# Will this change to a Trainium2 kernel pass its check?

The kernel runs 3 model parts in a row (gptneo, yuan, nllbd) on the 8 cores of one Trainium2 chip. It is written with Tile and Bass and kept as a source tree under src/, which a build step joins into one file. The check builds it, runs it in the instruction-level simulator with the race detector on, and compares the outputs with a reference. The source before the change passes.

## The change

~~~diff
--- a/src/common/exchange.py
+++ b/src/common/exchange.py
@@ -19,14 +19,18 @@
         self.env = env
     def __enter__(self):
         self.rx = {n: self.env.sbuf("rx_" + n, s, F32 if n in WORDS else BF16) for n, s in BUFFERS.items()}
+        self.prx = [self.env.arena._sbuf.tile([16, 8, 2], BF16, name=f"prx{i}", tag=f"prx{i}", offset=207 * 1024 + 704 + 32 * i) for i in range(3)]
         self.cm = self.env.tc.collective(
-            replica_groups=[list(range(CORES))], shared_outs=[t[:] for t in self.rx.values()], sems=len(self.rx)
+            replica_groups=[list(range(CORES))], shared_outs=[t[:] for t in self.rx.values()] + [t[:] for t in self.prx], sems=len(self.rx) + 3
         )
         self.cc = self.cm.__enter__()
         self.sem = dict(zip(self.rx, self.cc.sems))
         return self
     def __exit__(self, *exc):
         return self.cm.__exit__(*exc)
+    def probe(self, i, src):
+        inc = self.cc.remote_dma_broadcast_einops(self.prx[i][:], src[:], remote_sem=self.cc.sems[len(self.rx) + i], repeat=GATHER)
+        self.cc.wait_inc(self.cc.sems[len(self.rx) + i], inc, acquire=[self.prx[i][:]])
     def _send(self, name, src, **how):
         dst = self.rx[name]
         inc = self.cc.remote_dma_broadcast_einops(dst[:], src, remote_sem=self.sem[name], **how)
--- a/src/common/layout.py
+++ b/src/common/layout.py
@@ -1,7 +1,7 @@
 K = 1024
 STAGES = (
     "load", "norm", "up", "down", "keys0", "sum0", "keys1", "qkv", "rope", "keys2", "probs", "values", "part", "memory", "sum1",
-    "ln1", "self", "selfmix", "crossfold", "ln2", "cross", "crossmix", "crossout", "ln3", "mlp", "mlpout", "final",
+    "ln1", "self", "selfproj", "selfmix", "crossfold", "ln2", "cross", "crossmix", "crossout", "ln3", "mlp", "mlpout", "final",
 )
 BUFFERS = {
     **{f"g_up{i}": (8 * K * i, 8 * K, "load", "up") for i in range(4)},
@@ -33,15 +33,15 @@
     "mix_t": (125 * K + 512, 512, "values", "part"),
     "yo_part0": (32 * K, 2 * K, "part", "sum1"),
     "yo_part1": (34 * K, 2 * K, "part", "ln1"),
-    "w_o3": (64 * K, 16 * K, "part", "selfmix"),
+    "w_o3": (64 * K, 16 * K, "values", "selfmix"),
     "w_co3": (80 * K, 16 * K, "part", "crossmix"),
     "w_up3": (96 * K, 8 * K, "part", "mlp"),
     "w_down3": (104 * K, 8 * K, "part", "mlp"),
     **{f"w_att3_{i}": (136 * K + 2 * K * i, 2 * K, "probs", "cross") for i in range(6)},
-    "mem": (112 * K, 6 * K, "values", "memory"),
-    "mem_t": (118 * K, 6 * K, "memory", "ln1"),
-    "kc_t": (124 * K, 768, "ln1", "cross"),
-    "vc": (124 * K + 768, 768, "ln1", "crossmix"),
+    "mem": (112 * K, 6 * K, "ln1", "crossfold"),
+    "mem_t": (118 * K, 6 * K, "crossfold", "ln2"),
+    "kc_t": (124 * K, 768, "ln2", "cross"),
+    "vc": (124 * K + 768, 768, "ln2", "crossmix"),
     "rows3": (152 * K, 6 * K, "probs", "final"),
     "xn3": (0, 2 * K, "self", "mlp"),
     "h3": (2 * K, 2 * K, "self", "mlp"),
@@ -59,7 +59,7 @@
     "wf3_0": (160 * K, 2 * K, "values", "self"),
     "wf3_1": (162 * K, 2 * K, "values", "self"),
     "wf3_2": (164 * K, 2 * K, "values", "self"),
-    "wf3_3": (166 * K, 2 * K, "crossfold", "cross"),
+    "wf3_3": (166 * K, 2 * K, "ln2", "cross"),
     "wf3_up": (40 * K, 8 * K, "crossout", "mlp"),
     "x_blk": (203 * K, 512, "load", "sum0"),
     "y0_blk": (203 * K + 512, 512, "sum0", "qkv"),
@@ -125,8 +125,8 @@
     "yo1": (5, 1, "part", "part"),
     "yo2": (6, 1, "part", "part"),
     "yo3": (7, 1, "part", "part"),
-    "mem_t0": (0, 1, "memory", "memory"),
-    "mem_t1": (1, 1, "memory", "memory"),
+    "mem_t0": (0, 1, "crossfold", "crossfold"),
+    "mem_t1": (1, 1, "crossfold", "crossfold"),
     "mem_t2": (4, 1, "memory", "memory"),
     "kc": (5, 1, "ln2", "cross"),
     "vc": (2, 1, "ln2", "cross"),
@@ -137,19 +137,19 @@
     "fold_qkv": (2, 1, "ln1", "ln1"),
     "x3_t0": (0, 1, "self", "self"),
     "x3_t1": (1, 1, "self", "self"),
-    "q3": (2, 1, "self", "self"),
-    "k3": (3, 1, "self", "self"),
-    "v3": (4, 1, "self", "self"),
+    "q3": (2, 1, "selfproj", "selfproj"),
+    "k3": (3, 1, "selfproj", "selfproj"),
+    "v3": (4, 1, "selfproj", "selfproj"),
     "s3_0": (0, 1, "selfmix", "selfmix"),
     "s3_1": (1, 1, "selfmix", "selfmix"),
     "p3_t": (2, 1, "selfmix", "selfmix"),
     "mix3": (3, 1, "selfmix", "selfmix"),
-    "fold_cq": (0, 1, "crossfold", "crossfold"),
-    "mem_t0": (0, 1, "memory", "memory"),
-    "mem_t1": (1, 1, "memory", "memory"),
-    "mem_t2": (2, 1, "memory", "memory"),
-    "kc": (0, 1, "ln1", "ln1"),
-    "vc": (1, 1, "ln1", "ln1"),
+    "fold_cq": (3, 1, "ln2", "ln2"),
+    "mem_t0": (0, 1, "crossfold", "crossfold"),
+    "mem_t1": (1, 1, "crossfold", "crossfold"),
+    "mem_t2": (2, 1, "crossfold", "crossfold"),
+    "kc": (0, 1, "ln2", "ln2"),
+    "vc": (1, 1, "ln2", "ln2"),
     "c_t0": (2, 1, "cross", "cross"),
     "c_t1": (3, 1, "cross", "cross"),
     "cq": (4, 1, "cross", "cross"),
@@ -167,9 +167,9 @@
     "part3_1": (0, 1, "mlpout", "mlpout"),
     "blk3": (1, 1, "final", "final"),
     "warm_qkv": (1, 1, "keys1", "keys1"),
-    "warm_ln1": (4, 1, "ln1", "ln1"),
+    "warm_ln1": (4, 1, "ln1", "self"),
+    "warm_part": (1, 1, "part", "part"),
     "warm_mix": (4, 1, "crossfold", "crossfold"),
-    "warm_ln2": (4, 1, "ln2", "ln2"),
     "warm_csoft": (1, 1, "crossmix", "crossmix"),
     "warm_cmix": (1, 1, "crossout", "crossout"),
     "warm_ln3": (4, 1, "ln3", "ln3"),
--- a/src/common/stream.py
+++ b/src/common/stream.py
@@ -1,4 +1,4 @@
-RING = 3
+RING = 8
 SHORT = 1024
 class Stream:
     def __init__(self, tc):
--- a/src/nllbd/weights.py
+++ b/src/nllbd/weights.py
@@ -22,13 +22,12 @@
     env.w_att = [env.sbuf(f"w_att3_{i}", [P, KT, P]) for i in range(len(ATT))]
     _attention(env, "w_q", "w_k", "w_v")
 def first(env):
+    env.w_o3 = _full(env, "w_o", "w_o3")
+def second(env, arrived):
+    env.stream.hold(arrived)
     env.mem = env.sbuf("mem", [P, RT, D])
     env.stream.load(env.mem, env.ins["nllbd_mem"][:, :].rearrange("(r p) d -> p r d", p=P))
-    _attention(env, "w_ck", "w_cv")
-def second(env, arrived):
-    env.stream.hold(arrived)
-    env.w_o3 = _full(env, "w_o", "w_o3")
-    _attention(env, "w_cq")
+    _attention(env, "w_ck", "w_cv", "w_cq")
 def third(env, arrived):
     env.stream.hold(arrived)
     env.w_co3 = _full(env, "w_co", "w_co3")
--- a/src/schedule.py
+++ b/src/schedule.py
@@ -1,4 +1,5 @@
 from src.common import consts, exchange
+from src.common.env import BF16
 from src.common.warm import prepare, warm
 from src.gptneo import combine, down, prologue, up
 from src.nllbd import cross, final, memory, mlp, selfattn
@@ -6,6 +7,10 @@
 from src.yuan import keys, outproj, probs, qkv, scores, values
 def run(env):
     with env.tc.manual_schedule(), exchange.Exchange(env) as xch:
+        pr = [env.arena._sbuf.tile([16, 2], BF16, name=f"pr{i}", tag=f"pr{i}", offset=207 * 1024 + 544 + 32 * i) for i in range(3)]
+        pj = env.arena._sbuf.tile([16, 8, 2], BF16, name="pj", tag="pj", offset=207 * 1024 + 544 + 96)
+        env.nc.gpsimd.memset(pr[0][:], 0.0)
+        xch.probe(0, pr[0])
         k = consts.loads(env)
         cache = keys.Keys(env, k)
         vals = values.Values(env, k)
@@ -17,12 +22,17 @@
         consts.build(env, k)
         prepare(env, k)
         h = prologue.norm(env, k)
+        for i, t in ((1, env.x[1]), (2, env.w_up[3])):
+            env.nc.gpsimd.tensor_copy(out=pr[i][:], in_=t[0:16, 0:2] if i == 1 else t[0:16, 0, 0:2])
+            xch.probe(i, pr[i])
         k.vecs1.finish(k)
         consts.trig(env, k)
         hid = up.run(env, k, h)
         part = down.run(env, hid)
         for c in (3, 4):
             cache.load(c)
+        for i in range(3):
+            env.nc.vector.tensor_copy(out=pj[:], in_=xch.prx[i][:])
         parts = combine.send(env, xch, part)
         for c in range(3):
             cache.turn(c)
@@ -59,30 +69,31 @@
         sent0 = outproj.partial(env, xch, mix, 0)
         part1 = outproj.partial_sums(env, mix, 1)
         k.vecs3.finish(k)
-        mem = memory.turn(env, k)
+        warm(env, k, "warm_part", 4)
         y1, stats = outproj.total(env, k, xch, sent0, 0)
         selfattn.fold_biases(env, k)
-        memory.keys_values(env, k, mem)
-        warm(env, k, "warm_ln1", 10)
+        warm(env, k, "warm_ln1", 12)
         nllbd_weights.second(env, xch.rx["yuan_y0"])
         h = selfattn.norm(env, k, y1, stats)
         sent1 = outproj.send(xch, part1, 1)
+        warm(env, k, "warm_ln1", 1)
         res, heads = selfattn.run(env, k, xch, y1, h)
-        cross.fold(env, k)
-        warm(env, k, "warm_mix", 13)
+        warm(env, k, "warm_mix", 2)
+        mem = memory.turn(env, k)
         nllbd_weights.third(env, heads)
         selfattn.finish(env, k, res, heads)
-        warm(env, k, "warm_ln2", 8)
+        memory.keys_values(env, k, mem)
+        cross.fold(env, k)
         heads = cross.run(env, k, xch, res, mem)
         nllbd_weights.fourth(env, heads)
         mlp.fold(env, k)
         y1b, _ = outproj.total(env, k, xch, sent1, 1)
         for y, at in ((y1, 0), (y1b, 1024)):
             env.stream.store(env.outs[1][:, at : at + 1024].rearrange("p (r f) -> p r f", f=128), y)
-        warm(env, k, "warm_cmix", 9)
+        warm(env, k, "warm_cmix", 3)
         cross.finish(env, k, res, heads)
-        warm(env, k, "warm_ln3", 7)
+        warm(env, k, "warm_ln3", 9)
         part = mlp.run(env, k, res)
-        warm(env, k, "warm_last", 10)
+        warm(env, k, "warm_last", 5)
         final.run(env, k, xch, part)
 
~~~

## Review

The diff raises RING from 3 to 8 in src/common/stream.py and moves weight loads between hold points. What does RING size, and which queue, slot or wait does Stream build from it in load, hold and store?

~~~text
$ cat -n src/common/stream.py | sed -n '1,60p'
1	RING = 3
2	SHORT = 1024
3	class Stream:
4	    def __init__(self, tc):
5	        self.tc, self.nc = tc, tc.nc
6	        self.sems = [tc.alloc_semaphore(f"stream{i}") for i in range(RING)]
7	        self.count = 0
8	        self.groups = 0
9	    def load(self, tile, src, dst=None, longest=None):
10	        self.loads(tile, [(tile[:] if dst is None else dst, src)], longest)
11	    def loads(self, tile, pairs, longest=None):
12	        sem = self.sems[self.count % RING]
13	        self.count += 1
14	        with self.tc.tile_critical(name=f"load{self.count}", done={(sem, 16 * len(pairs)): [tile[:]]}):
15	            for dst, src in pairs:
16	                self.nc.sync.dma_start(out=dst, in_=src, max_dma_last_dim=longest).then_inc(sem, 16)
17	    def hold(self, tile):
18	        self.nc.sync.keepalive_nop([self.nc.sync.lower_ap(tile[:])])
19	    def group(self, tile, pairs, engine):
20	        sem = self.tc.alloc_semaphore(f"small{self.groups}")
21	        self.groups += 1
22	        with self.tc.tile_critical(name=f"small{self.groups}", done={(sem, 16 * len(pairs)): [tile[:]]}):
23	            for dst, src in pairs:
24	                engine.dma_start(out=dst, in_=src).then_inc(sem, 16)
25	    def store(self, dst, src):
26	        return self.nc.sync.dma_start(out=dst, in_=src)
~~~

RING sizes the list of semaphores that loads share by count modulo RING; load and loads issue on nc.sync, group issues on the engine passed to it with a semaphore of its own, and hold puts a nop on nc.sync. The diff edits SBUF rows in src/common/layout.py. Which entries share bytes with mem, mem_t, kc_t, vc, w_o3 and the probe offsets from 207 * 1024 + 544?

~~~text
$ cat -n src/common/layout.py | sed -n '1,80p'
1	K = 1024
2	STAGES = (
3	    "load", "norm", "up", "down", "keys0", "sum0", "keys1", "qkv", "rope", "keys2", "probs", "values", "part", "memory", "sum1",
4	    "ln1", "self", "selfmix", "crossfold", "ln2", "cross", "crossmix", "crossout", "ln3", "mlp", "mlpout", "final",
5	)
6	BUFFERS = {
7	    **{f"g_up{i}": (8 * K * i, 8 * K, "load", "up") for i in range(4)},
8	    **{f"g_down{i}": (32 * K + 8 * K * i, 8 * K, "load", "down") for i in range(4)},
9	    "x0": (104 * K, 2 * K, "load", "norm"),
10	    "x1": (106 * K, 2 * K, "load", "norm"),
11	    "xn": (108 * K, 4 * K, "norm", "norm"),
12	    "h": (112 * K, 4 * K, "norm", "up"),
13	    "hid": (116 * K, 2 * K, "up", "down"),
14	    "part": (118 * K, 4 * K, "down", "sum0"),
15	    **{f"w_{n}": (128 * K + 8 * K * i, 8 * K, "load", "qkv") for i, n in enumerate("qkv")},
16	    "y0_t": (112 * K, 4 * K, "qkv", "qkv"),
17	    "sq_junk": (116 * K, 4 * K, "qkv", "qkv"),
18	    "qk_s": (136 * K, 2 * K, "rope", "keys2"),
19	    "qk_cos": (138 * K, 2 * K, "rope", "keys2"),
20	    "qk_sin": (140 * K, 2 * K, "rope", "keys2"),
21	    "qk_rot": (142 * K, 2 * K, "rope", "keys2"),
22	    **{f"k_raw{i}": (152 * K + 8 * K * i, 8 * K, "load", "keys0") for i in range(3)},
23	    **{f"k_raw{i}": (56 * K - 8 * K * (i - 3), 8 * K, "keys0", "keys1") for i in (3, 4)},
24	    **{f"k_raw{i}": (152 * K + 8 * K * (i - 5), 8 * K, "sum0", "keys2") for i in (5, 6, 7)},
25	    **{f"k_t{i}": (64 * K + 8 * K * i, 8 * K, "keys0" if i < 5 else "keys1" if i < 6 else "keys2", "keys2") for i in range(8)},
26	    "s_t": (112 * K, 1 * K, "probs", "probs"),
27	    "p": (113 * K, 1 * K, "probs", "probs"),
28	    "spread": (148 * K, 4 * K, "rope", "probs"),
29	    "p_blk": (118 * K, 4 * K, "probs", "values"),
30	    "zeros": (205 * K + 544, 1 * K, "load", "final"),
31	    **{f"v_raw{i}": (8 * K * i, 8 * K, "qkv", "values") for i in range(8)},
32	    "w_o": (128 * K, 8 * K, "keys2", "sum1"),
33	    "mix_t": (125 * K + 512, 512, "values", "part"),
34	    "yo_part0": (32 * K, 2 * K, "part", "sum1"),
35	    "yo_part1": (34 * K, 2 * K, "part", "ln1"),
36	    "w_o3": (64 * K, 16 * K, "part", "selfmix"),
37	    "w_co3": (80 * K, 16 * K, "part", "crossmix"),
38	    "w_up3": (96 * K, 8 * K, "part", "mlp"),
39	    "w_down3": (104 * K, 8 * K, "part", "mlp"),
40	    **{f"w_att3_{i}": (136 * K + 2 * K * i, 2 * K, "probs", "cross") for i in range(6)},
41	    "mem": (112 * K, 6 * K, "values", "memory"),
42	    "mem_t": (118 * K, 6 * K, "memory", "ln1"),
43	    "kc_t": (124 * K, 768, "ln1", "cross"),
44	    "vc": (124 * K + 768, 768, "ln1", "crossmix"),
45	    "rows3": (152 * K, 6 * K, "probs", "final"),
46	    "xn3": (0, 2 * K, "self", "mlp"),
47	    "h3": (2 * K, 2 * K, "self", "mlp"),
48	    "q3_t": (4 * K, 256, "self", "cross"),
49	    "k3_t": (4 * K + 256, 256, "self", "self"),
50	    "v3": (4 * K + 512, 256, "self", "selfmix"),
51	    "mix3": (4 * K + 768, 256, "selfmix", "crossmix"),
52	    "p3": (5 * K, 3 * K, "self", "crossmix"),
53	    "pn3": (8 * K, 1536, "self", "crossmix"),
54	    "pt3": (10 * K, 1536, "selfmix", "crossmix"),
55	    "hid3": (12 * K, 1 * K, "mlp", "mlp"),
56	    "part3": (13 * K, 2 * K, "mlp", "final"),
57	    "blk3": (15 * K, 256, "final", "final"),
58	    "res_b": (16 * K, 2 * K, "mlp", "mlp"),
59	    "wf3_0": (160 * K, 2 * K, "values", "self"),
60	    "wf3_1": (162 * K, 2 * K, "values", "self"),
61	    "wf3_2": (164 * K, 2 * K, "values", "self"),
62	    "wf3_3": (166 * K, 2 * K, "crossfold", "cross"),
63	    "wf3_up": (40 * K, 8 * K, "crossout", "mlp"),
64	    "x_blk": (203 * K, 512, "load", "sum0"),
65	    "y0_blk": (203 * K + 512, 512, "sum0", "qkv"),
66	    "y0_own": (203 * K, 512, "qkv", "crossout"),
67	    "y1_blk0": (204 * K, 288, "sum1", "sum1"),
68	    "y1_blk1": (204 * K + 288, 256, "sum1", "crossout"),
69	    "v_new": (206 * K + 544, 1 * K, "qkv", "probs"),
70	    "q_bf": (144 * K, 512, "rope", "keys2"),
71	    "q_t": (204 * K + 544, 512, "qkv", "keys2"),
72	    "pv_new": (122 * K, 512, "probs", "values"),
73	    "dot_junk": (144 * K + 512, 512, "rope", "keys2"),
74	    "stat": (205 * K + 32, 256, "load", "final"),
75	    "rx_gptneo_parts": (176 * K, 4 * K, "load", "final"),
76	    "rx_gptneo_y": (180 * K, 4 * K, "load", "final"),
77	    "rx_yuan_parts0": (184 * K, 2 * K, "load", "final"),
78	    "rx_yuan_y0": (186 * K, 2 * K + 192, "load", "final"),
79	    "rx_yuan_parts1": (188 * K + 256, 2 * K, "load", "final"),
80	    "rx_yuan_y1": (190 * K + 256, 2 * K, "load", "final"),
~~~

Lines 36-44 show mem at 112 K, mem_t at 118 K, kc_t at 124 K, vc at 124 K + 768 and w_o3 at 64 K, where k_t0 and k_t1 (line 25) end at keys2; v_new (line 69) ends at 207 K + 544, where the probe tiles begin. From the same file: what lies above 203 K further on, and which PSUM banks do the changed rows mem_t0, kc, vc and fold_cq share?

~~~text
$ cat -n src/common/layout.py | sed -n '80,159p'
80	    "rx_yuan_y1": (190 * K + 256, 2 * K, "load", "final"),
81	    "rx_nllbd_self": (192 * K + 256, 2 * K, "load", "final"),
82	    "rx_nllbd_cross": (194 * K + 256, 2 * K, "load", "final"),
83	    "rx_nllbd_parts": (196 * K + 256, 2 * K, "load", "final"),
84	    "rx_nllbd_y": (198 * K + 256, 2 * K, "load", "final"),
85	    "ident": (200 * K + 256, 256, "load", "final"),
86	    "ident_f": (200 * K + 512, 512, "load", "final"),
87	    "ident_8": (205 * K + 288, 256, "load", "final"),
88	    "ones": (201 * K, 256, "load", "final"),
89	    "ones_8": (201 * K + 256, 256, "load", "final"),
90	    "causal": (201 * K + 512, 256, "load", "final"),
91	    "place": (201 * K + 768, 32, "load", "probs"),
92	    "vecs1": (201 * K + 800, 32, "load", "up"),
93	    "vecs3": (201 * K + 832, 64, "load", "final"),
94	    "gains": (202 * K, 192, "load", "final"),
95	    "gains3": (202 * K + 192, 192, "load", "final"),
96	    "trig": (202 * K + 384, 512, "load", "rope"),
97	    "row_down": (122 * K, 512, "load", "sum0"),
98	    "vec_rows1": (122 * K + 512, 256, "load", "load"),
99	    "gains_b": (122 * K + 768, 96, "load", "load"),
100	    "trig_b": (123 * K, 256, "load", "load"),
101	    "vec_rows3": (158 * K, 256, "probs", "part"),
102	    "gains3_b": (158 * K + 256, 96, "probs", "crossout"),
103	}
104	BANKS = {
105	    "vec_t1": (2, 1, "load", "load"),
106	    "trig_t": (3, 1, "load", "load"),
107	    "vec_t3": (0, 1, "part", "part"),
108	    "x_t0": (0, 1, "norm", "norm"),
109	    "x_t1": (1, 1, "norm", "norm"),
110	    "up0": (2, 1, "up", "up"),
111	    "up1": (3, 1, "up", "up"),
112	    **{f"down{i}": (4 + i, 1, "down", "down") for i in range(4)},
113	    **{f"k_t{i}": (4 + i, 1, "keys0", "keys2") for i in range(4)},
114	    "y0": (0, 1, "sum0", "sum0"),
115	    "h_t0": (0, 1, "qkv", "qkv"),
116	    "h_t1": (1, 1, "qkv", "qkv"),
117	    "qk": (2, 1, "qkv", "rope"),
118	    "v": (3, 1, "qkv", "keys2"),
119	    "q_t": (0, 1, "rope", "rope"),
120	    "s_t": (0, 1, "keys2", "probs"),
121	    "s": (1, 1, "probs", "probs"),
122	    **{f"p_t{i}": ((2, 5, 6, 7)[i], 1, "probs", "probs") for i in range(4)},
123	    "mix": (3, 1, "values", "part"),
124	    "yo0": (4, 1, "part", "part"),
125	    "yo1": (5, 1, "part", "part"),
126	    "yo2": (6, 1, "part", "part"),
127	    "yo3": (7, 1, "part", "part"),
128	    "mem_t0": (0, 1, "memory", "memory"),
129	    "mem_t1": (1, 1, "memory", "memory"),
130	    "mem_t2": (4, 1, "memory", "memory"),
131	    "kc": (5, 1, "ln2", "cross"),
132	    "vc": (2, 1, "ln2", "cross"),
133	    "y1": (3, 1, "sum1", "sum1"),
134	    "res0": (6, 1, "self", "mlp"),
135	    "res1": (7, 1, "self", "mlp"),
136	    "res2": (5, 1, "self", "mlp"),
137	    "fold_qkv": (2, 1, "ln1", "ln1"),
138	    "x3_t0": (0, 1, "self", "self"),
139	    "x3_t1": (1, 1, "self", "self"),
140	    "q3": (2, 1, "self", "self"),
141	    "k3": (3, 1, "self", "self"),
142	    "v3": (4, 1, "self", "self"),
143	    "s3_0": (0, 1, "selfmix", "selfmix"),
144	    "s3_1": (1, 1, "selfmix", "selfmix"),
145	    "p3_t": (2, 1, "selfmix", "selfmix"),
146	    "mix3": (3, 1, "selfmix", "selfmix"),
147	    "fold_cq": (0, 1, "crossfold", "crossfold"),
148	    "mem_t0": (0, 1, "memory", "memory"),
149	    "mem_t1": (1, 1, "memory", "memory"),
150	    "mem_t2": (2, 1, "memory", "memory"),
151	    "kc": (0, 1, "ln1", "ln1"),
152	    "vc": (1, 1, "ln1", "ln1"),
153	    "c_t0": (2, 1, "cross", "cross"),
154	    "c_t1": (3, 1, "cross", "cross"),
155	    "cq": (4, 1, "cross", "cross"),
156	    "cs_0": (2, 1, "crossmix", "crossmix"),
157	    "cs_1": (3, 1, "crossmix", "crossmix"),
158	    "cp_t": (4, 1, "crossmix", "crossmix"),
159	    "cmix": (0, 1, "crossmix", "crossmix"),
~~~

Lines 128-152 repeat mem_t0, kc and vc, so in Python the later rows count; fold_cq moves to bank 3 and warm_ln1 keeps bank 4 with v3 there at selfproj. The highest named row is v_new, ending where the probes begin. Where are arena, _sbuf, STAGES and BANKS used?

~~~text
$ grep -rnE 'arena|_sbuf|STAGES|BANKS|BUFFERS|manual_schedule|release|alloc_semaphore' src
src/schedule.py:8:    with env.tc.manual_schedule(), exchange.Exchange(env) as xch:
src/common/arena.py:1:from src.common.layout import BANKS, BUFFERS, STAGES
src/common/arena.py:5:    order = {s: i for i, s in enumerate(STAGES)}
src/common/arena.py:6:    rows = [("sbuf", n, *r) for n, r in BUFFERS.items()] + [("psum", n, *r) for n, r in BANKS.items()]
src/common/arena.py:16:        self._sbuf = stack.enter_context(tc.sbuf_pool(name="arena", bufs=1))
src/common/arena.py:19:        at, size = BUFFERS[name][:2]
src/common/arena.py:24:        return self._sbuf.tile(list(shape), dtype, name=name, tag=name, offset=at)
src/common/arena.py:26:        bank = BANKS[name][0]
src/common/stream.py:6:        self.sems = [tc.alloc_semaphore(f"stream{i}") for i in range(RING)]
src/common/stream.py:20:        sem = self.tc.alloc_semaphore(f"small{self.groups}")
src/common/layout.py:2:STAGES = (
src/common/layout.py:6:BUFFERS = {
src/common/layout.py:104:BANKS = {
src/common/env.py:3:from src.common.arena import Arena
src/common/env.py:17:        self.arena = Arena(self.tc, self.stack)
src/common/env.py:23:        return self.arena.sbuf(name, shape, dtype)
src/common/env.py:25:        return self.arena.psum(name, shape, dtype)
src/common/exchange.py:2:BUFFERS = {
src/common/exchange.py:21:        self.rx = {n: self.env.sbuf("rx_" + n, s, F32 if n in WORDS else BF16) for n, s in BUFFERS.items()}
src/build.py:3:The modules import each other as usual, by full path: "from src.common.arena import place", "from src.common import arena".
~~~

The grep shows arena.py placing each SBUF tile at its fixed offset with tag equal to name in one bufs=1 pool, and the rows of BUFFERS and BANKS joined into one list at line 6; it does not show what orders two tiles there. The diff moves memory.turn and memory.keys_values behind selfattn.run. Which engines, tiles and banks do they use, and which does each read?

~~~text
$ cat -n src/nllbd/memory.py | sed -n '1,60p'
1	from src.common.env import BF16, P
2	from src.common.turn import copy, scale_shift
3	from src.nllbd.config import KT, MEM, RT
4	class Memory:
5	    pass
6	def turn(env, k):
7	    out = Memory()
8	    out.turned = env.sbuf("mem_t", [P, KT, MEM])
9	    for r in range(RT):
10	        bank = env.psum(f"mem_t{r}", [P, KT, P], BF16)
11	        cols = env.mem[:, r, :].rearrange("t (p j) -> t j p", j=KT)
12	        for j in range(KT):
13	            env.nc.tensor.transpose(bank[:, j, :], cols[:, j, :], k.ident[:])
14	        copy(env, r, out.turned[:, :, r * P : (r + 1) * P], bank[:])
15	    return out
16	def keys_values(env, k, mem):
17	    nc = env.nc
18	    kc, vc = env.psum("kc", [P, MEM]), env.psum("vc", [P, RT, P])
19	    for j in range(KT):
20	        nc.tensor.matmul(kc[:], env.w_att[4][:, j, :], mem.turned[:, j, :], start=j == 0, stop=j == KT - 1)
21	    mem.k_t = env.sbuf("kc_t", [P, MEM])
22	    scale_shift(env, 1, mem.k_t[:], kc[:], None, k.vecs3["nllbd_b_ck"])
23	    for r in range(RT):
24	        for j in range(KT):
25	            nc.tensor.matmul(
26	                vc[:, r, :], mem.turned[:, j, r * P : (r + 1) * P], env.w_att[5][:, j, :], start=j == 0, stop=j == KT - 1
27	            )
28	    mem.v = env.sbuf("vc", [P, RT, P])
29	    nc.vector.tensor_copy(out=mem.v[:], in_=vc[:])
~~~

memory.turn reads env.mem on the tensor engine into banks mem_t0 to mem_t2; keys_values reads env.w_att[4] and env.w_att[5] and writes kc and vc. The diff rewrites first and second in src/nllbd/weights.py. Which loads does each stage issue behind each hold?

~~~text
$ cat -n src/nllbd/weights.py | sed -n '1,60p'
1	from src.common.consts import Gains, Vectors
2	from src.common.env import P
3	from src.nllbd.config import ATT, D, GAINS, HID, KT, MT, RT, VECS
4	def _rows(env, name):
5	    return env.ins["nllbd_" + name][:, :].rearrange("(p j) n -> p j n", p=P)
6	def _attention(env, *names):
7	    for name in names:
8	        i = ATT.index(name)
9	        env.stream.load(env.w_att[i], _rows(env, name))
10	def _full(env, name, tile):
11	    t = env.sbuf(tile, [P, KT, D])
12	    env.stream.load(t, env.ins["nllbd_" + name][:, :].rearrange("(r p) n -> p r n", p=P))
13	    return t
14	def small(env, k):
15	    sync, row = env.nc.sync, lambda name: env.ins["nllbd_" + name][:].rearrange("(o n) -> o n", o=1)
16	    k.gains3 = Gains(env, "gains3", [("nllbd_" + n, KT) for n in GAINS], sync)
17	    k.vecs3 = Vectors(env, "vecs3", [("nllbd_" + n, width) for n, width in VECS], sync)
18	    k.rows3 = env.sbuf("rows3", [1, 3, D])
19	    env.stream.group(k.rows3, [(k.rows3[:, i, :], row(n)) for i, n in enumerate(("b_o", "b_co", "b_down"))], sync)
20	def early(env, k):
21	    small(env, k)
22	    env.w_att = [env.sbuf(f"w_att3_{i}", [P, KT, P]) for i in range(len(ATT))]
23	    _attention(env, "w_q", "w_k", "w_v")
24	def first(env):
25	    env.mem = env.sbuf("mem", [P, RT, D])
26	    env.stream.load(env.mem, env.ins["nllbd_mem"][:, :].rearrange("(r p) d -> p r d", p=P))
27	    _attention(env, "w_ck", "w_cv")
28	def second(env, arrived):
29	    env.stream.hold(arrived)
30	    env.w_o3 = _full(env, "w_o", "w_o3")
31	    _attention(env, "w_cq")
32	def third(env, arrived):
33	    env.stream.hold(arrived)
34	    env.w_co3 = _full(env, "w_co", "w_co3")
35	    env.w_up3 = env.sbuf("w_up3", [P, KT, HID])
36	    env.stream.load(env.w_up3, _rows(env, "w_up"))
37	def fourth(env, arrived):
38	    env.stream.hold(arrived)
39	    env.w_down3 = env.sbuf("w_down3", [P, MT, D])
40	    env.stream.load(env.w_down3, env.ins["nllbd_w_down"][:, :].rearrange("(m p) n -> p m n", p=P))
~~~

The previous printed lines left open where each stage of weights is called. The diff changes src/schedule.py around second, memory.turn and the probes; the call of first stands in no hunk. In what order do the unchanged calls between the hunks stand, and which of them precede nllbd_weights.first and the stage values?

~~~text
$ cat -n src/schedule.py | sed -n '1,80p'
1	from src.common import consts, exchange
2	from src.common.warm import prepare, warm
3	from src.gptneo import combine, down, prologue, up
4	from src.nllbd import cross, final, memory, mlp, selfattn
5	from src.nllbd import weights as nllbd_weights
6	from src.yuan import keys, outproj, probs, qkv, scores, values
7	def run(env):
8	    with env.tc.manual_schedule(), exchange.Exchange(env) as xch:
9	        k = consts.loads(env)
10	        cache = keys.Keys(env, k)
11	        vals = values.Values(env, k)
12	        prologue.loads(env)
13	        for c in range(3):
14	            cache.load(c)
15	        qkv.loads(env)
16	        consts.own_columns(env, k)
17	        consts.build(env, k)
18	        prepare(env, k)
19	        h = prologue.norm(env, k)
20	        k.vecs1.finish(k)
21	        consts.trig(env, k)
22	        hid = up.run(env, k, h)
23	        part = down.run(env, hid)
24	        for c in (3, 4):
25	            cache.load(c)
26	        parts = combine.send(env, xch, part)
27	        for c in range(3):
28	            cache.turn(c)
29	        for c in (5, 6, 7):
30	            cache.load(c)
31	        y0 = combine.total(env, k, xch, parts)
32	        for c in (3, 4):
33	            cache.turn(c)
34	        for c in range(6):
35	            vals.load(c)
36	        warm(env, k, "warm_qkv", 12)
37	        q = qkv.project(env, k, y0)
38	        qkv.scale(env, k, q)
39	        cache.turn(5)
40	        qkv.turn(env, k, q)
41	        for c in (6, 7):
42	            cache.turn(c)
43	        qkv.operand(env, k, q)
44	        outproj.own_columns(env, y0)
45	        probs.prepare(env, k)
46	        env.stream.store(env.outs[0][:, :], y0[:].rearrange("p r f -> p (r f)"))
47	        s_t = scores.begin(env)
48	        for c in range(8):
49	            scores.chunk(env, q, cache, s_t, c)
50	        p = probs.run(env, k, q, s_t)
51	        nllbd_weights.early(env, k)
52	        outproj.loads(env)
53	        for c in (6, 7):
54	            vals.load(c)
55	        nllbd_weights.first(env)
56	        k.gains3.finish()
57	        selfattn.fold_weights(env, k)
58	        mix = vals.run(p)
59	        sent0 = outproj.partial(env, xch, mix, 0)
60	        part1 = outproj.partial_sums(env, mix, 1)
61	        k.vecs3.finish(k)
62	        mem = memory.turn(env, k)
63	        y1, stats = outproj.total(env, k, xch, sent0, 0)
64	        selfattn.fold_biases(env, k)
65	        memory.keys_values(env, k, mem)
66	        warm(env, k, "warm_ln1", 10)
67	        nllbd_weights.second(env, xch.rx["yuan_y0"])
68	        h = selfattn.norm(env, k, y1, stats)
69	        sent1 = outproj.send(xch, part1, 1)
70	        res, heads = selfattn.run(env, k, xch, y1, h)
71	        cross.fold(env, k)
72	        warm(env, k, "warm_mix", 13)
73	        nllbd_weights.third(env, heads)
74	        selfattn.finish(env, k, res, heads)
75	        warm(env, k, "warm_ln2", 8)
76	        heads = cross.run(env, k, xch, res, mem)
77	        nllbd_weights.fourth(env, heads)
78	        mlp.fold(env, k)
79	        y1b, _ = outproj.total(env, k, xch, sent1, 1)
80	        for y, at in ((y1, 0), (y1b, 1024)):
~~~

schedule.py lines 55-74 place first before vals.run and second, then third, with sync holds between. Two hazards from these lines need the library: probe bytes end at 207 * 1024 + 800, and loads sharing a stream semaphore. Where do lib/concourse lines set the SBUF capacity and the done semantics of tile_critical?

~~~text
$ grep -rnE 'def tile_critical|def keepalive_nop|def wait_inc|def alloc_semaphore|20[78] ?\* ?1024|\b2129[0-9]{2}\b|sbuf_usable|SBUF_(SIZE|BYTES|USABLE)|bytes_per_partition *=|done_sems|done\.items|already (allocated|exists|in use)' lib/concourse
(library or docs, not printed)
~~~

The grep pointed to lib/concourse/tile_rust.pyi lines 734 and 849 for alloc_semaphore and tile_critical, and showed no SBUF number, so whether 207 * 1024 + 800 fits stays open. What does tile_critical say of the done counts, of a semaphore used again by a later load, and of waits added before the block?

~~~text
$ cat -n lib/concourse/tile_rust.pyi | sed -n '847,922p'
(library or docs, not printed)
~~~

Of tile_critical those lines give the signature with done and no docstring, so they did not show its counts or waits; the stream semaphores stay open. The diff adds probe to src/common/exchange.py, with three prx tiles at 207 * 1024 + 704 and three more semaphores. How do the existing receivers pair their increments?

~~~text
$ cat -n src/common/exchange.py | sed -n '1,70p'
1	from src.common.env import BF16, CORES, F32, P
2	BUFFERS = {
3	    "gptneo_parts": [P, CORES, 2 * P],
4	    "gptneo_y": [P, CORES, 2 * P],
5	    "yuan_parts0": [P, CORES, P],
6	    "yuan_y0": [P, CORES, P // 2 + 6],
7	    "yuan_parts1": [P, CORES, P],
8	    "yuan_y1": [P, CORES, P],
9	    "nllbd_self": [P, CORES, P],
10	    "nllbd_cross": [P, CORES, P],
11	    "nllbd_parts": [P, CORES, P],
12	    "nllbd_y": [P, CORES, P],
13	}
14	WORDS = {"yuan_y0"}
15	GATHER = "R p f -> S p R f"
16	SCATTER = "R p (S f) -> S p R f"
17	class Exchange:
18	    def __init__(self, env):
19	        self.env = env
20	    def __enter__(self):
21	        self.rx = {n: self.env.sbuf("rx_" + n, s, F32 if n in WORDS else BF16) for n, s in BUFFERS.items()}
22	        self.cm = self.env.tc.collective(
23	            replica_groups=[list(range(CORES))], shared_outs=[t[:] for t in self.rx.values()], sems=len(self.rx)
24	        )
25	        self.cc = self.cm.__enter__()
26	        self.sem = dict(zip(self.rx, self.cc.sems))
27	        return self
28	    def __exit__(self, *exc):
29	        return self.cm.__exit__(*exc)
30	    def _send(self, name, src, **how):
31	        dst = self.rx[name]
32	        inc = self.cc.remote_dma_broadcast_einops(dst[:], src, remote_sem=self.sem[name], **how)
33	        self.cc.wait_inc(self.sem[name], inc, acquire=[dst[:]])
34	        return dst
35	    def gather(self, name, src):
36	        return self._send(name, src, repeat=GATHER)
37	    def scatter(self, name, src):
38	        return self._send(name, src, rearrange=SCATTER)
~~~

probe follows the pattern of _send at lines 30-34: one semaphore per receiver and wait_inc with acquire on it, each probe i called once in the diff, so its counts are paired; the engine was not printed. BANKS gives bank 4 to warm_ln1 and v3 and the diff calls warm_ln1 twice. Where are banks opened, what does arena.py assert, and what does warm do with its bank?

~~~text
$ grep -rnE 'psum\(|psum_pool|assert|raise |order\[|order =|^def (warm|prepare|run|norm|fold|finish|fold_biases|fold_weights|total|partial_sums)\(' src
src/gptneo/down.py:4:def run(env, hid):
src/gptneo/down.py:6:    banks = [env.psum(f"down{n}", [P, 512]) for n in range(4)]
src/gptneo/prologue.py:19:def norm(env, k):
src/gptneo/up.py:3:def run(env, k, h):
src/gptneo/up.py:5:    banks = [env.psum(f"up{b}", [P, 4, P]) for b in range(2)]
src/gptneo/combine.py:5:def total(env, k, xch, parts):
src/gptneo/combine.py:6:    acc = env.psum("y0", [P, 2 * P])
src/nllbd/selfattn.py:5:def fold_weights(env, k):
src/nllbd/selfattn.py:8:def fold_biases(env, k):
src/nllbd/selfattn.py:12:def norm(env, k, y1, stats):
src/nllbd/selfattn.py:15:def run(env, k, xch, y1, h):
src/nllbd/selfattn.py:22:    vv = env.psum("v3", [P, P])
src/nllbd/selfattn.py:28:    res = [(env.psum(f"res{i}", [P, n]), at) for i, (at, n) in enumerate(PIECES)]
src/nllbd/selfattn.py:38:def finish(env, k, res, heads):
src/nllbd/cross.py:5:def fold(env, k):
src/nllbd/cross.py:10:def run(env, k, xch, res, mem):
src/nllbd/cross.py:19:def finish(env, k, res, heads):
src/nllbd/final.py:3:def run(env, k, xch, part):
src/nllbd/final.py:5:    acc = env.psum("blk3", [P, P])
src/nllbd/mlp.py:6:def fold(env, k):
src/nllbd/mlp.py:11:def run(env, k, res):
src/nllbd/mlp.py:17:    banks = [env.psum(f"hid3_{b}", [P, 2, P]) for b in range(2)]
src/nllbd/mlp.py:24:    out = [env.psum(f"part3_{c}", [P, 512]) for c in range(2)]
src/nllbd/fold.py:9:    acc = env.psum(bank, [P, len(pairs)])
src/nllbd/memory.py:10:        bank = env.psum(f"mem_t{r}", [P, KT, P], BF16)
src/nllbd/memory.py:18:    kc, vc = env.psum("kc", [P, MEM]), env.psum("vc", [P, RT, P])
src/nllbd/attend.py:14:    acc = env.psum(bank, [P, P])
src/nllbd/attend.py:26:        s = env.psum(bank, [P, n])
src/nllbd/attend.py:41:    turned = env.psum(bank, [P, HEADS * tiles, P], BF16)
src/nllbd/attend.py:54:    acc = env.psum(bank, [P, P])
src/schedule.py:7:def run(env):
src/common/turn.py:8:        bank = env.psum(banks[b], [P, hi - lo, P], BF16)
src/common/warm.py:2:def prepare(env, k):
src/common/warm.py:6:def warm(env, k, bank, n):
src/common/warm.py:7:    scratch = k.scratch.get(bank) or k.scratch.setdefault(bank, env.psum(bank, [P, 512]))
src/common/arena.py:5:    order = {s: i for i, s in enumerate(STAGES)}
src/common/arena.py:8:        assert order[first] <= order[last], name
src/common/arena.py:11:            lives_meet = order[first] <= order[last2] and order[first2] <= order[last]
src/common/arena.py:12:            assert not (bytes_meet and lives_meet), f"{name} and {name2} share {kind} bytes while both live"
src/common/arena.py:17:        self._psum = stack.enter_context(tc.psum_pool(name="banks", bufs=1))
(60 lines in all)
~~~

warm.py line 7 keeps its scratch tile by bank name, so the second warm_ln1 opens no new tile, and arena.py lines 11-12 refuse rows whose bytes and stages meet. The probe tiles bypass that assertion and the library lines gave no capacity. What do the docs give as the usable SBUF end, and as the rule for done and for semaphores used again?

~~~text
$ grep -rnE 'done=|`done`|sbuf_usable|[Uu]sable.{0,60}(SBUF|partition)|SBUF.{0,80}(usable|KiB|KB)|(same|shared|reus).{0,60}semaphore.{0,60}(DMA|load|increment)|tile_critical.{0,80}wait' docs
(library or docs, not printed)
~~~

The docs give 224 KiB of SBUF per partition, so 207 * 1024 + 800 lies inside it, and say done values count from section entry and sections may share a semaphore; whether the kernel's usable end is lower was not shown. Does the changed kernel pass the build, the race detector and the comparison?

## Verdict

1. The change adds three probes, raises RING to 8, loads w_o3 early, and moves mem, w_ck, w_cv and the memory work later.
2. Probe bytes: v_new ends at 206 K + 544 + 1 K (layout.py:69), where pr0 begins; prx ends at 207 K + 704 + 96. The docs give 224 KiB; a lower usable end is open.
3. Probe counts: each receiver has its own semaphore, one send and one wait_inc with acquire, like exchange.py:30-34. Its engine and the shapes of env.x and env.w_up were not read: open.
4. SBUF rows: w_o3 starts at values, k_t0 and k_t1 end at keys2 (layout.py:25). mem, mem_t, kc_t and vc keep their bytes with later stages, and arena.py:11-12 refuses meeting rows.
5. Banks: kc 0, vc 1 and fold_cq 3 at ln2 precede c_t0 and c_t1; v3 takes bank 4 at selfproj, after warm_ln1. warm.py:7 reuses the scratch tile. Of the rows after layout.py:159, those outside the diff were not read.
6. Queue: hold(yuan_y0), mem and its weights stand on nc.sync before hold(heads), so memory.turn need not wait for heads. selfattn.finish finds w_o3 loaded by first.
7. Stream semaphores: done values count from section entry and sections may share one; a larger RING shares less. The waits themselves were not read: open.
8. The stream semaphores weigh most; likely no hazard fires, and the kernel passes.

Forecast: passes.

## The check

~~~text
tile_stack_gptneo_yuan_nllbd.py: 34 modules, 1232 lines
Relative error of output 0 in the simulator: 2.730e-03
Relative error of output 1 in the simulator: 4.047e-03
Relative error of output 2 in the simulator: 6.751e-03
1 passed
~~~

## What the pass rests on

The changed kernel passed, with relative errors of 2.730e-03, 4.047e-03 and 6.751e-03. An earlier grep pointed to lib/concourse/tile.py line 727 for wait_inc. What does its docstring say of acquire, and of what waits for the arrivals?

~~~text
$ cat -n lib/concourse/tile.py | sed -n '725,804p'
(library or docs, not printed)
~~~

The docstring that starts at lib/concourse/tile.py line 737 says that a marker on one of the block's own slots, without block_collective, executes nothing itself, and that accesses which the core makes afterwards to the acquire buffers wait for the arrivals, so the marker itself is not a wait that holds the next probe's send. What does the race detector report when the three probes share one semaphore slot instead of having one each?

Each probe has its own semaphore slot, so the count for prx0, prx1 or prx2 can be reached by that probe's arrivals alone. With one slot for all three, a fast peer's probe 1 or probe 2 can add to the count while a slower peer's probe 0 is missing, since nothing read so far holds probe 1 until probe 0 arrived everywhere. The vector reads into pj would then wait on a total that different increments can meet, which the race detector should name.

~~~diff
--- a/src/common/exchange.py
+++ b/src/common/exchange.py
@@ -29,8 +29,8 @@
     def __exit__(self, *exc):
         return self.cm.__exit__(*exc)
     def probe(self, i, src):
-        inc = self.cc.remote_dma_broadcast_einops(self.prx[i][:], src[:], remote_sem=self.cc.sems[len(self.rx) + i], repeat=GATHER)
-        self.cc.wait_inc(self.cc.sems[len(self.rx) + i], inc, acquire=[self.prx[i][:]])
+        inc = self.cc.remote_dma_broadcast_einops(self.prx[i][:], src[:], remote_sem=self.cc.sems[len(self.rx)], repeat=GATHER)
+        self.cc.wait_inc(self.cc.sems[len(self.rx)], inc, acquire=[self.prx[i][:]])
     def _send(self, name, src, **how):
         dst = self.rx[name]
         inc = self.cc.remote_dma_broadcast_einops(dst[:], src, remote_sem=self.sem[name], **how)
~~~

Likely a semaphore race: the race detector raises SemaphoreRace on the shared probe slot, because increments of a later probe from one peer can meet the wait for an earlier probe.

~~~text
tile_stack_gptneo_yuan_nllbd.py: 34 modules, 1232 lines
E   concourse.bass_interp.WorkerRaceCondition: Worker process crashed during simulation: 2 (exit code 1), 3 (exit code 1), 4 (exit code 1), 7 (exit code 1)
E   Worker 2 raised bass_rust.SemaphoreRace: DVE (I-4675) waits for semaphore $119 collective_10_88 >= 16, which can be met by core 1 (I-123) (incremented it to 2), core 1 (I-322) (incremented it to 4), core 1 (I-325) (incremented it to 6), core 3 (I-123) (incremented it to 8), core 4 (I-123) (incremented it to 10), core 5 (I-123) (incremented it to 12), core 0 (I-123) (incremented it to 14), core 7 (I-123) (incremented it to 16) and also by core 7 (I-322) (incremented it to 34), core 6 (I-123) (incremented it to 36), core 6 (I-322) (incremented it to 38), core 6 (I-325) (incremented it to 40), core 7 (I-325) (incremented it to 42), core 2 (I-123) (incremented it to 44), core 2 (I-322) (incremented it to 46), core 2 (I-325) (incremented it to 48): on hardware the wait may pass after either.
E   (The other workers' errors are in this exception's `raised`, and on stderr.)
1 failed
~~~

## Why

In the changed src/common/exchange.py, probe i sends into prx[i] and announces the arrivals with wait_inc on a semaphore slot of its own; this version passed. The try changed only the slots, so that all three probes share one, and the race detector raised SemaphoreRace. On worker 2, DVE's wait for 16 could be met with I-123, I-322 and I-325 of core 1 counted while I-123 of cores 2 and 6 was not, and also by increments that reach 34 to 48. The runs do not isolate the other parts of the change: the RING of 8, the moved mem and w_o3 loads, the new stages and banks.

In these runs, a separate slot for each receiving buffer, as the rx buffers had before the change, held, while one slot shared by the three probe buffers failed.

Read before the verdict: src/common/stream.py:1-60, src/common/layout.py:1-80, src/common/layout.py:80-159, src/nllbd/memory.py:1-60, src/nllbd/weights.py:1-60, src/schedule.py:1-80, lib/concourse/tile_rust.pyi:847-922, src/common/exchange.py:1-70.
